# Will this change to a Trainium2 kernel pass its check?

The kernel runs 3 model parts in a row (vith, stable3, phimoe) on the 8 cores of one Trainium2 chip. It is written with Tile and Bass and kept as a source tree under src/, which a build step joins into one file. The check builds it, runs it in the instruction-level simulator with the race detector on, and compares the outputs with a reference. The source before the change passes.

## The change

~~~diff
--- a/src/schedule.py
+++ b/src/schedule.py
@@ -48,7 +48,8 @@
     for g in c.GROUPS:
         ln2.open_exchanges(env, g)
         ln2.clear(env, g)
-    attn.run(env, fold.Bias(env, (attend.MIX, *attend.WEIGHTS)).steps())
+    bias = fold.Bias(env, (attend.MIX, 0, 1)).steps()
+    attn.run(env, bias[0:5])
     for g in c.GROUPS:
         oproj.begin(env, g)
     for n in range(3):
@@ -61,7 +62,9 @@
     oproj.piece(env, c.R, 1)
     oproj.piece(env, c.R, 2)
     h2 = ln2.normalize(env, c.R)
-    warm.pe(env, 20, 0)
+    for step in bias[5:]:
+        step()
+    warm.pe(env, 10, 2)
     up.run(env, c.Z, [lambda: ln2.turned(env, c.R, h2), lambda: ln2.keep(env, c.R)], fold.weight_steps(env),
            lambda last: env.stream.start(moe_load.up(env, 0), after=last))
     lm_hand.open_exchanges(env)
~~~

## Review

The change moves part of the fold.Bias steps from attn.run to after ln2.normalize, replaces attend.WEIGHTS with 0, 1 and alters warm.pe(env, 20, 0) to warm.pe(env, 10, 2). How does src/schedule.py order the steps around attn.run, ln2.normalize, warm.pe and up.run?

~~~text
$ cat -n src/schedule.py | sed -n '1,80p'
1	import concourse.bass as bass
2	from concourse import mybir
3	from src.common import attend, consts, warm
4	from src.common.arena import Arena
5	from src.common.consts import Consts
6	from src.common.rank0 import Rank0
7	from src.common.stream import Stream
8	from src.phimoe import config as mc, hand as moe_hand, layer as moe, load as moe_load, plan as moe_plan, route
9	from src.stable3 import fold, hand as lm_hand, layer, load as lm_load, oproj as lm_oproj, plan as lm_plan, reduce as lm_reduce
10	from src.vith import attn, config as c, down, front, ln2, load, oproj, plan, reduce, up
11	PE, ACT, DVE, POOL = (getattr(mybir.EngineType, name) for name in ("PE", "Activation", "DVE", "Pool"))
12	SBUF_BYTES = 205 * 1024
13	def run(env, stack):
14	    tc, nc = env.tc, env.nc
15	    bufs = consts.BUFFERS + warm.BUFFERS + plan.BUFFERS + lm_plan.BUFFERS + moe_plan.BUFFERS
16	    sbuf = stack.enter_context(tc.tile_pool(name="arena", bufs=1))
17	    psum = stack.enter_context(tc.tile_pool(name="banks", bufs=1, space=bass.MemoryType.PSUM))
18	    env.small = stack.enter_context(tc.tile_pool(name="small", bufs=4))
19	    env.arena = Arena(sbuf, psum, bufs, SBUF_BYTES)
20	    print("arena peak", env.arena.peak)
21	    env.stream, env.rank0, env.moves = Stream(env), Rank0(env), {}
22	    env.x1, env.x1_parts, env.h2T_all, env.hidT, env.got, env.y0, env.got_mix, env.got3, env.w_in = {}, {}, {}, {}, {}, {}, {}, {}, {}
23	    with tc.manual_schedule(engines={PE, ACT, DVE, POOL}):
24	        begin(env)
25	        vith(env)
26	        stable3(env)
27	        phimoe(env)
28	def begin(env):
29	    env.consts = k = Consts(env)
30	    warm.begin(env)
31	    env.stream.start([k.columns_load(0)] + load.first(env) + [k.columns_load(1)] + lm_load.qkv(env) + load.rest(env) + lm_load.rest(env)
32	                     + moe_load.gates(env))
33	    load.own_rows(env)
34	    env.qkT = env.place("vith.qkT")
35	    attend.pad(env, env.qkT, 2)
36	    k.make_columns(0)
37	    warm.pe(env, 22, 7)
38	    front.begin(env)
39	def constants(env):
40	    env.consts.rest()
41	    env.consts.make_columns(1)
42	    fold.columns(env)
43	    for g in c.GROUPS:
44	        attn.open_exchange(env, g)
45	    route.constants(env)
46	def vith(env):
47	    front.run(env, constants)
48	    for g in c.GROUPS:
49	        ln2.open_exchanges(env, g)
50	        ln2.clear(env, g)
51	    attn.run(env, fold.Bias(env, (attend.MIX, *attend.WEIGHTS)).steps())
52	    for g in c.GROUPS:
53	        oproj.begin(env, g)
54	    for n in range(3):
55	        oproj.piece(env, c.Z, n)
56	    h2 = ln2.normalize(env, c.Z)
57	    oproj.piece(env, c.R, 0)
58	    ln2.turned(env, c.Z, h2)
59	    down.open_exchanges(env, c.Z)
60	    ln2.keep(env, c.Z)
61	    oproj.piece(env, c.R, 1)
62	    oproj.piece(env, c.R, 2)
63	    h2 = ln2.normalize(env, c.R)
64	    warm.pe(env, 20, 0)
65	    up.run(env, c.Z, [lambda: ln2.turned(env, c.R, h2), lambda: ln2.keep(env, c.R)], fold.weight_steps(env),
66	           lambda last: env.stream.start(moe_load.up(env, 0), after=last))
67	    lm_hand.open_exchanges(env)
68	    down.open_exchanges(env, c.R)
69	    layer.begin(env)
70	    sums = reduce.Reduce(env, c.Z, (0, 1, 2))
71	    down.run(env, c.Z, [lambda m=m: sums.begin(m) for m in range(3)])
72	    up.run(env, c.R)
73	    moe.prepare(env)
74	    for m in range(3):
75	        sums.finish(m)
76	    warm.pe(env, 8, 3)
77	    lm_hand.run(env, env.y0[c.Z][0:c.Z.own, :], (6, 7))
78	    down.run(env, c.R)
79	    warm.pe(env, 8, 6)
80	def stable3(env):
~~~

src/schedule.py line 51 passes banks (attend.MIX, *attend.WEIGHTS) to fold.Bias and all steps to attn.run. Inside tc.manual_schedule at line 23 order counts. How many steps does fold.Bias make, and which banks and tiles do they touch?

~~~text
$ cat -n src/stable3/fold.py | sed -n '1,34p'
1	from concourse import mybir
2	from src.common import mm
3	from src.common.env import F32
4	from src.stable3 import config as c
5	OP = mybir.AluOpType
6	ACT = mybir.ActivationFunctionType
7	STRIP = 32
8	def columns(env):
9	    b = env.b_cols = env.place("stable3.b_cols")
10	    env.nc.gpsimd.memset(b[:], 0.0)
11	    at = env.consts.first_column("stable3_b_a")
12	    env.nc.gpsimd.tensor_copy(b[:, :, 0], env.consts.columns[:, at:at + 2 * c.KT])
13	class Bias:
14	    def __init__(self, env, banks):
15	        self.env, self.banks = env, banks
16	        self.rows = env.bias3 = env.place("stable3.bias")
17	    def steps(self):
18	        return [lambda n=n, m=m: self._step(n, m) for n in range(3) for m in range(5)]
19	    def _step(self, n, m):
20	        env = self.env
21	        if m == 0:
22	            self.ps = env.bank(self.banks[n], [128, c.WIDTH], F32, "bias3")
23	        for x in range(4):
24	            k = 5 * x + m
25	            w = (env.w_lo, env.w_hi)[k // c.KT][:, n, k % c.KT, :]
26	            env.nc.tensor.matmul(self.ps[x * STRIP:(x + 1) * STRIP, :], env.b_cols[:, k, :], w, start=m == 0, stop=m == 4)
27	        if m == 4:
28	            mm.copy(env, "act", self.rows[:, n * c.WIDTH:(n + 1) * c.WIDTH], self.ps[:])
29	def weight_steps(env):
30	    return [lambda k=k: _weight(env, k) for k in range(c.KT)]
31	def _weight(env, k):
32	    lo, hi, gain = env.w_lo[:, :, k, :], env.w_hi[:, :, k, :], env.consts.column
33	    env.nc.scalar.activation(lo, lo, ACT.Copy, scale=gain("stable3_g_a", k))
34	    env.nc.vector.scalar_tensor_tensor(lo, hi, gain("stable3_g_a", c.KT + k), lo, op0=OP.mult, op1=OP.add)
~~~

fold.Bias makes 15 steps, five per bank, each group ended by an act copy into stable3.bias. At which points does src/vith/attn.py call the steps it is given?

~~~text
$ cat -n src/vith/attn.py | sed -n '1,80p'
1	from concourse import mybir
2	from src.common import attend, mm, turn
3	from src.common.env import BF16
4	from src.common.exchange import Exchange
5	from src.vith import config as c
6	ACT = mybir.ActivationFunctionType
7	class Unit:
8	    def __init__(self, env, g, heads):
9	        self.env, self.g, self.heads = env, g, heads
10	        self.q, self.k = env.qkT, env.qkT[:, c.HEADS:, :]
11	    def fronts(self):
12	        self.m = self.env.small.tile([128, len(self.heads), self.g.tiles], BF16, name="row_max")
13	        return [lambda x=x, n=n: self._front(x, n) for x in range(len(self.heads)) for n in range(self.g.tiles)]
14	    def backs(self):
15	        if self.heads[0] == 0:
16	            self.env.pT[self.g] = self.env.place(self.g.buf("pT"))
17	        return [lambda j=j: self._back(j) for j in range(c.TILES)]
18	    def _front(self, x, n):
19	        env, h, here = self.env, self.heads[x], slice((self.g.first + n) * 128, (self.g.first + n + 1) * 128)
20	        ps = env.bank(attend.SCORES[n % 2], [128, 2, 512], name="s_tr")
21	        for y in range(2):
22	            env.nc.tensor.matmul(ps[:, y, 0:384], self.q[:, h, here], self.k[:, h, y * 384:(y + 1) * 384], start=True, stop=True)
23	        attend.row_max(env, self.m[:, x, n:n + 1], ps[:, :, 0:384])
24	    def rows(self):
25	        env, g, first = self.env, self.g, self.heads[0]
26	        ps = env.bank(attend.ROWS, [128, len(self.heads), g.tokens], name="max_row")
27	        row = ps[attend.ROW:attend.ROW + 1, :, :]
28	        for x in range(len(self.heads)):
29	            for n in range(g.tiles):
30	                attend.max_to_row(env, row[:, x, n * 128:(n + 1) * 128], self.m[:, x, n:n + 1])
31	        mm.copy(env, "act", self.q[attend.ROW:attend.ROW + 1, first:first + len(self.heads), g.cols], row)
32	    def _back(self, j):
33	        env, first, n = self.env, self.heads[0], len(self.heads)
34	        ps = env.bank(attend.WEIGHTS[j % 2], [128, n, self.g.tokens], name="s_rt")
35	        for x, h in enumerate(self.heads):
36	            env.nc.tensor.matmul(ps[:, x, :], self.k[:, h, j * 128:(j + 1) * 128], self.q[:, h, self.g.cols], start=True, stop=True)
37	        attend.weights(env, env.pT[self.g][:, first:first + n, j, :], ps[:], c.SCALE)
38	class Mix:
39	    def __init__(self, env, g):
40	        self.env, self.g, self.rows = env, g, {}
41	        self.sendA, self.sendB = env.place(g.buf("mixA")), env.place(g.buf("mixB"))
42	    def values(self, n):
43	        env, pT = self.env, self.env.pT[self.g]
44	        ps = env.bank((attend.MIX, attend.SCORES[0])[n % 2], [128, c.HEADS, c.HD + 1], name="mix")
45	        for h in range(c.HEADS):
46	            mm.group(env, ps[:, h, :], [(pT[:, h, j, n * 128:(n + 1) * 128], env.v[:, j, h, :]) for j in range(c.TILES)])
47	        rows = self.rows[n] = env.place("vith.mix", n % 3)
48	        attend.divide(env, rows[:].rearrange("p (h e) -> p h e", h=c.HEADS), ps[:], c.HEADS, c.HD)
49	    def turn(self, n):
50	        env, rows = self.env, self.rows[n]
51	        pA, pB = (env.bank(attend.SCORES[1] + x, [128, 128], BF16, "mixT") for x in range(2))
52	        turn.block(env, pA[:], rows[:, 0:128])
53	        turn.block(env, pB[0:32, :], rows[:, 128:160])
54	        own = slice(16 * n, 16 * n + 16)
55	        mm.copy(env, "act", self.sendA[:, :, own], pA[:].rearrange("p (s b) -> p s b", b=16))
56	        mm.copy(env, "dve", self.sendB[:, :, own], pB[0:32, :].rearrange("p (s b) -> p s b", b=16))
57	    def send(self):
58	        self.env.moves[self.g, "mix"].send(("rearrange", self.sendA, "R p S j -> S p R j", {}),
59	                                           ("rearrange", self.sendB, "R (x b) S j -> S (R b) x j", {"b": 16}))
60	def open_exchange(env, g):
61	    env.got_mix[g] = env.place(g.buf("gotA")), env.place(g.buf("gotB"))
62	    env.moves[g, "mix"] = Exchange(env, *env.got_mix[g])
63	def run(env, fillers):
64	    env.pT = {}
65	    z0, z1, r = Unit(env, c.Z, (0,)), Unit(env, c.Z, (1,)), Unit(env, c.R, (0, 1))
66	    attend.weave(z0.fronts(), fillers)
67	    front = z1.fronts()
68	    front[0]()
69	    z0.rows()
70	    attend.weave(front[1:], z0.backs())
71	    front = r.fronts()
72	    front[0]()
73	    z1.rows()
74	    attend.weave(front[1:], z1.backs())
75	    z, back = Mix(env, c.Z), r.backs()
76	    z.values(0)
77	    r.rows()
78	    z.values(1)
79	    for n in range(4):
80	        back[n]()
~~~

attn.run weaves the steps with z0.fronts. So groups n=1 and n=2 now run later, on banks 0 and 1. How does src/common/arena.py place tiles and banks?

~~~text
$ cat -n src/common/arena.py | sed -n '1,63p'
1	import random
2	from dataclasses import dataclass
3	from concourse import mybir
4	from src.common import clock
5	BANK = 2048
6	GRAIN = 64
7	@dataclass(frozen=True)
8	class Buf:
9	    name: str
10	    shape: tuple
11	    dtype: object
12	    first: str
13	    last: str
14	    copies: int = 1
15	    @property
16	    def bytes(self):
17	        n = mybir.dt.size(self.dtype)
18	        for d in self.shape[1:]:
19	            n *= d
20	        return -(-n // GRAIN) * GRAIN
21	    @property
22	    def life(self):
23	        return clock.at(self.first), clock.at(self.last)
24	def _fit(bufs):
25	    placed, offsets = [], {}
26	    for b in bufs:
27	        size, (lo, hi) = b.bytes * b.copies, b.life
28	        assert lo <= hi, f"{b.name}: lives backwards"
29	        at = 0
30	        for o, n in sorted((o, n) for o, n, (s, e) in placed if s <= hi and lo <= e):
31	            if at + size <= o:
32	                break
33	            at = max(at, o + n)
34	        placed.append((at, size, (lo, hi)))
35	        offsets[b.name] = at
36	    return offsets, max(o + n for o, n, _ in placed)
37	def solve(bufs, limit):
38	    rng = random.Random(1)
39	    by_size = sorted(bufs, key=lambda b: (-b.bytes * b.copies, b.name))
40	    best = _fit(by_size)
41	    for _ in range(400):
42	        if best[1] <= limit:
43	            break
44	        best = min(best, _fit(sorted(by_size, key=lambda b: -b.bytes * b.copies * rng.uniform(0.5, 2))), key=lambda f: f[1])
45	    assert best[1] <= limit, f"the buffers need {best[1]} bytes of {limit}"
46	    return best
47	class Arena:
48	    def __init__(self, sbuf, psum, bufs, limit):
49	        self.sbuf, self.psum = sbuf, psum
50	        self.bufs = {b.name: b for b in bufs}
51	        assert len(self.bufs) == len(bufs), "two buffers of one name"
52	        self.offsets, self.peak = solve(bufs, limit)
53	        self.count = 0
54	    def place(self, name, copy=0):
55	        b = self.bufs[name]
56	        assert 0 <= copy < b.copies
57	        self.count += 1
58	        label = f"{name.replace('.', '_')}_{self.count}"
59	        return self.sbuf.tile(list(b.shape), b.dtype, name=label, tag=label, offset=self.offsets[name] + copy * b.bytes)
60	    def bank(self, first, shape, dtype, name="ps"):
61	        self.count += 1
62	        label = f"{name}_{self.count}"
63	        return self.psum.tile(list(shape), dtype, name=label, tag=label, offset=first * BANK)
~~~

Until when does src/stable3/plan.py place stable3.bias and stable3.b_cols?

~~~text
$ cat -n src/stable3/plan.py | sed -n '1,28p'
1	from src.common.arena import Buf
2	from src.common.env import BF16, F32, P
3	from src.stable3 import config as c
4	BUFFERS = (
5	    Buf("stable3.w_lo", (P, 3, c.KT, c.WIDTH), BF16, "start", "stable3.first"),
6	    Buf("stable3.w_hi", (P, 3, c.KT, c.WIDTH), BF16, "start", "vith.down.z"),
7	    Buf("stable3.b_cols", (P, 2 * c.KT, 32), BF16, "start", "vith.qkv"),
8	    Buf("stable3.bias", (P, 3 * c.WIDTH), BF16, "start", "stable3.first"),
9	    Buf("stable3.w_o", (P, 3, c.DIM), BF16, "start", "phimoe.hand"),
10	    Buf("stable3.trig", (P, 2, c.TILES, c.ROPE), BF16, "start", "stable3.first"),
11	    Buf("stable3.zn", (c.OWN, c.HALF), BF16, "stable3.hand", "stable3.hand"),
12	    Buf("stable3.zT", (P, c.KT // 2, c.OWN), BF16, "stable3.hand", "stable3.hand", 2),
13	    Buf("stable3.zT_all", (P, 8, c.KT // 2, c.OWN), BF16, "vith.up.z", "stable3.qkv", 2),
14	    Buf("stable3.hT", (P, c.KT, P), BF16, "stable3.hand", "stable3.first", c.TILES),
15	    Buf("stable3.qk", (P, 2 * c.HEADS, c.HD), BF16, "stable3.qkv", "stable3.first", 4),
16	    Buf("stable3.turned", (P, 4, 2 * c.HEADS, c.ROPE), BF16, "stable3.qkv", "stable3.first", 2),
17	    Buf("stable3.v", (P, c.TILES, c.HEADS, c.HD + 1), BF16, "vith.down.z", "stable3.attn"),
18	    Buf("stable3.qkT", (P, 2 * c.HEADS, c.TOKENS), BF16, "vith.down.z", "stable3.attn"),
19	    Buf("stable3.pT", (P, c.HEADS, c.PT[-1]), BF16, "stable3.first", "stable3.attn"),
20	    Buf("stable3.mix", (P, c.WIDTH), BF16, "stable3.first", "stable3.attn", 2),
21	    Buf("stable3.mixT", (P, 3, c.TOKENS), BF16, "vith.down.z", "phimoe.hand"),
22	    Buf("stable3.part.0", (P, 2, c.DIM // 2), BF16, "stable3.first", "phimoe.hand", 2),
23	    Buf("stable3.got.0", (P, 2, c.DIM // 2), BF16, "vith.up.r", "phimoe.hand", 2),
24	    Buf("stable3.part.1", (P, 2, c.DIM // 2), BF16, "stable3.attn", "stable3.reduce", 2),
25	    Buf("stable3.got.1", (P, 2, c.DIM // 2), BF16, "stable3.first", "stable3.reduce", 2),
26	    Buf("stable3.y1.0", (P, c.DIM), BF16, "stable3.first", "phimoe.reduce"),
27	    Buf("stable3.y1.1", (P, c.DIM), BF16, "stable3.reduce", "phimoe.reduce"),
28	)
~~~

Hazards named so far: stable3.b_cols is planned to end at vith.qkv, so its bytes may belong to another tile when the moved bias matmuls read them; banks 0 and 1 may be shared with oproj or up; the wait of weight_steps on w_lo and w_hi. In what order do the phases of src/common/clock.py stand?

~~~text
$ cat -n src/common/clock.py | sed -n '1,11p'
1	STAGES = (
2	    "start",
3	    "vith.qkv", "vith.attn.z", "vith.attn.r",
4	    "vith.oproj.z", "vith.ln2.z", "vith.oproj.r", "vith.ln2.r",
5	    "vith.up.z", "vith.down.z", "vith.up.r", "vith.reduce.z", "stable3.hand", "vith.down.r",
6	    "stable3.qkv", "stable3.first", "stable3.attn", "phimoe.hand",
7	    "phimoe.up", "stable3.reduce", "phimoe.down", "phimoe.reduce",
8	    "end",
9	)
10	def at(stage):
11	    return STAGES.index(stage)
~~~

On clock.py ln2.r has index 7, so the moved reads of stable3.b_cols stand six stages after its planned end at vith.qkv. Which buffers of src/vith/plan.py start after vith.qkv and could take the bytes of stable3.b_cols?

~~~text
$ cat -n src/vith/plan.py | sed -n '1,43p'
1	from src.common.arena import Buf
2	from src.common.env import BF16, P
3	from src.vith import config as c
4	ONCE = (
5	    Buf("vith.x", (P, c.DIM), BF16, "start", "vith.qkv", 6),
6	    Buf("vith.xn", (P, c.DIM), BF16, "vith.qkv", "vith.qkv", 4),
7	    Buf("vith.hT", (P, c.KT, c.TOKENS), BF16, "vith.qkv", "vith.qkv"),
8	    Buf("vith.w_qkv", (P, 3, c.KT, 160), BF16, "start", "vith.qkv"),
9	    Buf("vith.b_qkv", (1, c.QKV), BF16, "start", "vith.qkv"),
10	    Buf("vith.qk", (P, 320), BF16, "vith.qkv", "vith.qkv", 3),
11	    Buf("vith.v", (P, c.TILES, c.HEADS, c.HD + 1), BF16, "vith.qkv", "vith.attn.r"),
12	    Buf("vith.qkT", (P, 4, c.TOKENS), BF16, "start", "vith.attn.r"),
13	    Buf("vith.mix", (P, 160), BF16, "vith.attn.z", "vith.attn.r", 3),
14	    Buf("vith.w_oA", (P, 8, c.DIM), BF16, "start", "vith.oproj.r"),
15	    Buf("vith.w_oB", (P, 2, c.DIM), BF16, "start", "vith.oproj.r"),
16	    Buf("vith.b_o", (1, c.DIM), BF16, "start", "vith.oproj.r"),
17	    Buf("vith.b_down", (64, c.DIM), BF16, "start", "vith.up.z"),
18	    Buf("vith.w_up", (P, c.KT, c.FF), BF16, "start", "vith.up.r"),
19	    Buf("vith.w_down", (P, c.FT, c.DIM), BF16, "start", "vith.down.r"),
20	)
21	def _group(g):
22	    def at(stage):
23	        return "stable3.qkv" if (stage, g) == ("reduce", c.R) else f"vith.{stage}.{g.name}"
24	    last = "stable3.reduce" if g is c.Z else "phimoe.hand"
25	    turned = at("ln2") if g is c.Z else "vith.up.z"
26	    return (
27	        Buf(g.buf("pT"), (P, c.HEADS, c.TILES, g.tokens), BF16, "vith.attn.z", at("attn")),
28	        Buf(g.buf("mixA"), (P, 8, g.own), BF16, at("attn"), at("oproj")),
29	        Buf(g.buf("mixB"), (32, 8, g.own), BF16, at("attn"), at("oproj")),
30	        Buf(g.buf("gotA"), (P, 8, g.own), BF16, "start", at("oproj")),
31	        Buf(g.buf("gotB"), (P, 2, g.own), BF16, "start", at("oproj")),
32	        Buf(g.buf("x_own"), (g.own, c.DIM), BF16, "start", at("oproj")),
33	        Buf(g.buf("x1_hi"), (P, c.DIM), BF16, "vith.attn.z", at("reduce")),
34	        Buf(g.buf("x1_lo"), (P, c.DIM), BF16, "vith.attn.z", at("reduce")),
35	        Buf(g.buf("h2"), (g.own, c.DIM), BF16, at("ln2"), turned),
36	        Buf(g.buf("h2T"), (P, c.KT // 2, g.own), BF16, at("ln2"), turned, 2),
37	        Buf(g.buf("h2T_all"), (P, 8, c.KT // 2, g.own), BF16, "vith.attn.z", at("up"), 2),
38	        Buf(g.buf("hidT"), (P, c.FT, g.tokens), BF16, at("up"), at("down")),
39	        Buf(g.buf("part"), (P, g.tiles, 512), BF16, at("down"), at("reduce"), 3),
40	        Buf(g.buf("got"), (P, g.tiles, 512), BF16, "vith.ln2.z", at("reduce"), 3),
41	        Buf(g.buf("y0"), (P, c.DIM), BF16, "vith.ln2.r", last),
42	    )
43	BUFFERS = ONCE + _group(c.Z) + _group(c.R)
~~~

Which tiles and banks does src/vith/ln2.py place or clear before the moved reads of stable3.b_cols?

~~~text
$ cat -n src/vith/ln2.py | sed -n '1,44p'
1	from src.common import mm, norm, turn
2	from src.common.env import BF16
3	from src.common.exchange import Exchange
4	from src.vith import config as c
5	def normalize(env, g):
6	    mean, rstd = norm.stats_of(env, [[x[:] for x in env.x1[g]]], c.EPS)
7	    h2 = env.place(g.buf("h2"))
8	    shift = norm.shift_of(env, mean, rstd)
9	    for n, (at, width) in enumerate(c.cuts()):
10	        out, x = h2[:, at:at + width], env.x1[g][n][:]
11	        if n == 0:
12	            norm.apply(env, "act", out, x, rstd, shift)
13	        else:
14	            norm.normalize(env, out, x, mean, rstd)
15	    return h2
16	def open_exchanges(env, g):
17	    env.h2T_all[g] = [env.place(g.buf("h2T_all"), x) for x in range(2)]
18	    for x in range(2):
19	        env.moves[g, "h2T", x] = Exchange(env, env.h2T_all[g][x])
20	def turned(env, g, h2):
21	    n = c.KT // 2
22	    for x in range(2):
23	        h2T = env.place(g.buf("h2T"), x)
24	        ps = [env.bank(bank, [128, n, g.own], BF16, "h2T") for bank in (6 if g is c.Z else 2, 7)]
25	        for k in range(n):
26	            turn.block(env, ps[k % 2][:, k, :], turn.features(h2, c.KT, n * x + k))
27	        for k in range(n):
28	            norm.gain_bias(env, "act" if k % 2 else "dve", h2T[:, k, :], ps[k % 2][:, k, :],
29	                           env.consts.column("vith_g_m", n * x + k), env.consts.column("vith_b_m", n * x + k))
30	        env.moves[g, "h2T", x].gather(h2T, "R p k j -> S p R k j")
31	def keep(env, g):
32	    hi, lo = env.x1_parts[g]
33	    for n, (at, width) in enumerate(c.cuts()):
34	        cols = (slice(0, g.own), slice(at, at + width))
35	        mm.copy(env, "act", hi[cols], env.x1[g][n][:])
36	        env.nc.vector.tensor_sub(lo[cols], env.x1[g][n][:], hi[cols])
37	    own = slice(0, g.own)
38	    env.nc.vector.tensor_add(lo[own, :], lo[own, :], env.b_down[own, :])
39	def clear(env, g):
40	    env.x1_parts[g] = env.place(g.buf("x1_hi")), env.place(g.buf("x1_lo"))
41	    for part in env.x1_parts[g]:
42	        for row in (32, 64):
43	            if row >= g.own:
44	                env.nc.gpsimd.memset(part[row:row * 2, :], 0.0)
~~~

Which banks does src/vith/oproj.py hold, and when does it place x1 tiles?

~~~text
$ cat -n src/vith/oproj.py | sed -n '1,12p'
1	from src.vith import config as c
2	def begin(env, g):
3	    env.x1[g] = [env.bank((0 if g is c.Z else 3) + n, [g.own, width], name="x1") for n, (_, width) in enumerate(c.cuts())]
4	def piece(env, g, n):
5	    nc, (gotA, gotB), (at, width) = env.nc, env.got_mix[g], c.cuts()[n]
6	    out, cols = env.x1[g][n][:], slice(at, at + width)
7	    nc.tensor.matmul(out, env.consts.ones[0:1, 0:g.own], env.b_o[:, cols], start=True, stop=False)
8	    nc.tensor.matmul(out, env.consts.ident[0:g.own, 0:g.own], env.x_own[g][:, cols], start=False, stop=False)
9	    for r in range(8):
10	        nc.tensor.matmul(out, gotA[:, r, :], env.w_oA[:, r, cols], start=False, stop=False)
11	    for x in range(2):
12	        nc.tensor.matmul(out, gotB[:, x, :], env.w_oB[:, x, cols], start=False, stop=x == 1)
~~~

In oproj.py, x1 of Z holds banks from 0 and of R from 3. Which banks and engines does src/vith/up.py use right after the moved steps and warm.pe(env, 10, 2)?

~~~text
$ cat -n src/vith/up.py | sed -n '1,43p'
1	from concourse import mybir
2	from src.common import mm
3	from src.vith import config as c
4	ACT = mybir.ActivationFunctionType
5	BANKS = {c.Z: (6, 0, 1, 3, 4), c.R: (6, 3, 6, 3, 6)}
6	class Up:
7	    def __init__(self, env, g):
8	        self.env, self.g = env, g
9	        env.hidT[g] = env.place(g.buf("hidT"))
10	        self.ps = {}
11	    def half(self, f, x):
12	        env, g, n = self.env, self.g, c.KT // 2
13	        if x == 0:
14	            self.ps[f] = env.bank(BANKS[g][f], [128, 8, g.own], name="up")
15	        w = env.w_up[:].rearrange("p k (m f) -> p k f m", f=c.FT)
16	        for k in range(n):
17	            self.last = env.nc.tensor.matmul(self.ps[f][:], w[:, n * x + k, f, :], env.h2T_all[g][x][:, :, k, :], start=x == 0 and k == 0, stop=x == 1 and k == n - 1)
18	    def gelu(self, f):
19	        g = self.g
20	        out = self.env.hidT[g][:, f, :].rearrange("p (i s b) -> p s i b", i=g.tiles, s=8)
21	        self.env.nc.scalar.activation(out, self.ps[f][:].rearrange("p s (i b) -> p s i b", b=16), ACT.Gelu_apprx_tanh,
22	                                      bias=self.env.consts.column("vith_b_up", f))
23	def run(env, g, between=(), fillers=(), middle=None):
24	    up, fillers = Up(env, g), list(fillers)
25	    if g is c.R:
26	        for f in range(c.FT):
27	            up.half(f, 0)
28	            up.half(f, 1)
29	            up.gelu(f)
30	        return
31	    for x in range(2):
32	        for f in range(c.FT):
33	            up.half(f, x)
34	            if x == 0 and f < len(between):
35	                between[f]()
36	            if x == 1:
37	                up.gelu(f)
38	            if fillers:
39	                fillers.pop(0)()
40	        if x == 0 and middle:
41	            middle(up.last)
42	    for filler in fillers:
43	        filler()
~~~

up.py uses banks 6, 0, 1, 3, 4 for Z. Which lines of docs say how tiles at one explicit offset are ordered, and what a late access to the older tile does?

~~~text
$ grep -rnE 'offset=|same bytes|overlapp|older tile|released tile|after its release|deadlock' docs
(library or docs, not printed)
~~~

The docs grep pointed to docs/trainium-docs/programming-models/02-tile.md lines 48 to 65 on offsets. What does that page say of a read of an older tile whose bytes a later tile has written?

~~~text
$ cat -n docs/trainium-docs/programming-models/02-tile.md | sed -n '46,66p'
(library or docs, not printed)
~~~

Lines 48 to 62 of 02-tile.md: a tile placed with offset= has its first write held until every tile already written at those bytes has been used for the last time. So the moved reads can hold up such a write. The final offset of stable3.b_cols was not computed: the loop at arena.py lines 41 to 44 tries randomly weighted orders if the size order exceeds the limit. So it stays open whether a later tile lies over b_cols, so that its first write waits for the moved matmuls.

## Verdict

1. Ten of the 15 bias steps (groups n=1, n=2) move from attn.run to after ln2.normalize of R; the banks of attend.WEIGHTS become 0 and 1, and the warm-up bank 0 becomes 2.
2. Banks: x1 of Z holds 0 to 2 (oproj.py line 3), last read by ln2.keep at schedule.py line 60, before the moved steps. ln2.turned of R takes bank 2 and up takes 0 and 1 afterwards (ln2.py line 24, up.py line 5). Tile adds the waits; closed.
3. Weights: weight_steps writes w_lo inside up.run, after the moved matmuls in program order. w_hi is planned to vith.down.z, bias to stable3.first; closed.
4. stable3.b_cols is planned to end at vith.qkv (plan.py line 7), but fold.py line 26 now reads it after ln2.normalize of R. Tiles planned from vith.attn.z on, such as pT, x1_hi and h2T_all, may take its bytes.
5. 02-tile.md line 48, of tiles placed with offset=: a tile's first write waits for the last use of an older tile already written there. Formerly that use stood at the head of attn.run, so such a write could wait briefly. Now an exp into pT, standing before the mix sends, would wait for matmuls behind oproj, which needs those sends: a cycle.
6. The offset of b_cols was not computed, so the overlap remains open. It weighs most: likely deadlock.

Forecast: deadlock.

## The check

~~~text
tile_stack_vith_stable3_phimoe.py: 44 modules, 1491 lines
E   concourse.bass_interp.DeadlockException: Deadlock detected!
E   Tile phimoe_w_down_371_2998 (needed by I-5190, InstRemoteWaitInc from src/common/stream.py:12) is waiting for a slot of tag 'phimoe_w_down_371' (without tag= or offset=, a tile's tag is its name) of pool 'arena' (bufs=1); live tiles on the bytes of that tag's free slots: stable3_w_lo_16_127.
E   Tile phimoe_w_down_365_2992 (needed by I-5184, InstRemoteWaitInc from src/common/stream.py:12) is waiting for a slot of tag 'phimoe_w_down_365' (without tag= or offset=, a tile's tag is its name) of pool 'arena' (bufs=1); live tiles on the bytes of that tag's free slots: stable3_w_lo_16_127.
E   Tile phimoe_w_down_369_2996 (needed by I-5188, InstRemoteWaitInc from src/common/stream.py:12) is waiting for a slot of tag 'phimoe_w_down_369' (without tag= or offset=, a tile's tag is its name) of pool 'arena' (bufs=1); live tiles on the bytes of that tag's free slots: stable3_w_lo_16_127.
E   Tile phimoe_w_down_367_2994 (needed by I-5186, InstRemoteWaitInc from src/common/stream.py:12) is waiting for a slot of tag 'phimoe_w_down_367' (without tag= or offset=, a tile's tag is its name) of pool 'arena' (bufs=1); live tiles on the bytes of that tag's free slots: stable3_w_lo_16_127.
E   Tile vith_pT_r_121_779 (needed by I-823, InstActivation from src/common/attend.py:18) is waiting for a slot of tag 'vith_pT_r_121' (without tag= or offset=, a tile's tag is its name) of pool 'arena' (bufs=1); live tiles on the bytes of that tag's free slots: stable3_b_cols_55_474.
E   Tile mixT_133_851 (needed by I-853, InstMatmult from src/common/turn.py:3) is waiting for a slot of tag 'mixT_133' (without tag= or offset=, a tile's tag is its name) of pool 'banks' (bufs=1); live tiles on the bytes of that tag's free slots: mixT_128_824.
E   If tiles on the same bytes must be live at the same time, give one of them other bytes, for example with offset= or a larger ring window.
Core 0 deadlocked waiting for tile slot phimoe_w_down_371_2998 (space=SB, bytes=524288, tag=Some("phimoe_w_down_371_arena_95")) in I-5190
Core 0 deadlocked waiting for tile slot phimoe_w_down_365_2992 (space=SB, bytes=524288, tag=Some("phimoe_w_down_365_arena_95")) in I-5184
Core 0 deadlocked waiting for tile slot phimoe_w_down_369_2996 (space=SB, bytes=524288, tag=Some("phimoe_w_down_369_arena_95")) in I-5188
Core 0 deadlocked waiting for tile slot phimoe_w_down_367_2994 (space=SB, bytes=524288, tag=Some("phimoe_w_down_367_arena_95")) in I-5186
Core 0 deadlocked waiting for tile slot vith_pT_r_121_779 (space=SB, bytes=786432, tag=Some("vith_pT_r_121_arena_95")) in I-823
Core 0 deadlocked waiting for tile slot mixT_133_851 (space=PSUM, bytes=262144, tag=Some("mixT_133_banks_98")) in I-853
(cores stuck: [0]; every core's waits and its program are in check.log)
1 failed
~~~

## Finding the cause

The overlap left open lies under vith.pT.r: its exp write (attend.py line 18) waits for stable3_b_cols, and mixT waits behind it. What arena peak did the build print against 209920, and which other b_cols waits does the log list?

~~~text
$ grep -rnE 'arena peak|b_cols' check.log
22884:E   Tile vith_pT_r_121_779 (needed by I-823, InstActivation from src/common/attend.py:18) is waiting for a slot of tag 'vith_pT_r_121' (without tag= or offset=, a tile's tag is its name) of pool 'arena' (bufs=1); live tiles on the bytes of that tag's free slots: stable3_b_cols_55_474.
~~~

The grep finds no arena peak line, and pT.r is the tile whose wait names b_cols. So the early planned end of stable3.b_cols let pT.r lie on its bytes. The patch extends the planned life to vith.ln2.r, the stage of the moved reads. Does the arena still fit, and does the build then order everything?

The message names vith_pT_r, needed by the exp at src/common/attend.py line 18, waiting for bytes on which stable3_b_cols is live. src/stable3/plan.py line 7 ends b_cols at vith.qkv, so the arena put pT.r, which starts at vith.attn.z, on its bytes. Tile holds the first write of pT.r until the last read of b_cols. The added lines "for step in bias[5:]: step()" put that read (src/stable3/fold.py line 26) after ln2.normalize of R. On PE it stands behind oproj and the mix transposes, which need the attention weights; mixT waits in the message as well. So the exp waits for the matmul and the matmul for the exp. Before the change the last read stood in the first weave of attn.run, ahead of r.backs.

~~~diff
--- a/src/stable3/plan.py
+++ b/src/stable3/plan.py
@@ -4,7 +4,7 @@
 BUFFERS = (
     Buf("stable3.w_lo", (P, 3, c.KT, c.WIDTH), BF16, "start", "stable3.first"),
     Buf("stable3.w_hi", (P, 3, c.KT, c.WIDTH), BF16, "start", "vith.down.z"),
-    Buf("stable3.b_cols", (P, 2 * c.KT, 32), BF16, "start", "vith.qkv"),
+    Buf("stable3.b_cols", (P, 2 * c.KT, 32), BF16, "start", "vith.ln2.r"),
     Buf("stable3.bias", (P, 3 * c.WIDTH), BF16, "start", "stable3.first"),
     Buf("stable3.w_o", (P, 3, c.DIM), BF16, "start", "phimoe.hand"),
     Buf("stable3.trig", (P, 2, c.TILES, c.ROPE), BF16, "start", "stable3.first"),
~~~

The arena likely still finds a placement within 209920 bytes, though the new life can change the layout. No tile first written up to vith.ln2.r shares bytes with b_cols by plan, so the build likely orders all instructions and the check likely passes.

~~~text
tile_stack_vith_stable3_phimoe.py: 44 modules, 1491 lines
Relative error of output 0 in the simulator: 3.467e-03
Relative error of output 1 in the simulator: 5.079e-03
Relative error of output 2 in the simulator: 6.134e-03
1 passed
~~~

## Why

The change put the last matmuls that read stable3.b_cols (src/stable3/fold.py line 26) behind oproj, which reads the exchanged mix. src/stable3/plan.py line 7 still ended b_cols at vith.qkv, and the message shows it live on the bytes that vith.pT.r needed. By 02-tile.md line 48, a tile placed with offset= has its first write held until tiles already written there are used for the last time. So the activation at src/common/attend.py line 18 waited for matmuls behind oproj, and the build deadlocked. With the end at vith.ln2.r the check passed; that edit can also move other tiles, so the runs do not isolate this overlap.

In these runs, a planned end at vith.qkv held with the last b_cols read in attn.run's first weave and failed with reads after ln2.normalize of R, which held with the end at vith.ln2.r.

Read before the verdict: src/schedule.py:1-80, src/stable3/fold.py:1-34, src/vith/attn.py:1-80, src/common/arena.py:1-63, src/stable3/plan.py:1-28, src/common/clock.py:1-11, src/vith/plan.py:1-43, src/vith/ln2.py:1-44, src/vith/oproj.py:1-12, src/vith/up.py:1-43, docs/trainium-docs/programming-models/02-tile.md:46-66.
